# Will this change to a Trainium2 kernel pass its check?

The kernel runs 3 model parts in a row (starcoder3, gmlpb, pe) on the 8 cores of one Trainium2 chip. It is written with Tile and Bass and kept as a source tree under src/, which a build step joins into one file. The check builds it, runs it in the instruction-level simulator with the race detector on, and compares the outputs with a reference. The source before the change passes.

## The change

~~~diff
--- a/src/common/rope.py
+++ b/src/common/rope.py
@@ -1,33 +1,34 @@
 from src.common.banks import half
 from src.common.kit import ALU
-def table(s, raw, loaded, tiles, width, twice, wide, ring, out):
-    dve, pe = s.dve, s.pe
-    i, w = wide.take(dve)
+def tables(s, raws, loaded, tiles, width, twice, wides, ring, outs):
+    dve, pe, act, marks = s.dve, s.pe, s.act, []
     dve.wait(loaded)
-    if twice:
-        parts = [w[:, :, h * width : (h + 1) * width] for h in range(2)]
-    else:
-        v = w.rearrange("p t (h c two) -> p t h c two", h=2, two=2)
-        parts = [v[:, :, h, :, e] for h in range(2) for e in range(2)]
-    for part in parts:
-        mark = dve.mark(dve.e.tensor_copy(part, raw))
-    b, ps = ring.take(pe)
-    pe.wait(mark, s.m["ident"])
-    for t in range(tiles):
-        last = pe.e.transpose(half(ps)[:, t * 128 : (t + 1) * 128], w[:, t], s.c["ident"])
-    done = pe.mark(last)
-    wide.give(i, done)
-    dve.wait(done)
-    mark = dve.mark(dve.e.tensor_copy(out.rearrange("f (p t) -> f t p", t=tiles), half(ps)[:, : tiles * 128].rearrange("f (t p) -> f t p", t=tiles)))
-    ring.give(b, mark)
-    return mark
+    for raw, w in zip(raws, wides):
+        if twice:
+            parts = [w[:, :, h * width : (h + 1) * width] for h in range(2)]
+        else:
+            v = w.rearrange("p t (h c two) -> p t h c two", h=2, two=2)
+            parts = [v[:, :, h, :, e] for h in range(2) for e in range(2)]
+        for part in parts:
+            mark = dve.mark(dve.e.tensor_copy(part, raw))
+        marks.append(mark)
+    for w, out, mark in zip(wides, outs, list(marks)):
+        b, ps = ring.take(pe)
+        pe.wait(mark, s.m["ident"])
+        for t in range(tiles):
+            last = pe.e.transpose(half(ps)[:, t * 128 : (t + 1) * 128], w[:, t], s.c["ident"])
+        act.wait(pe.mark(last))
+        src = half(ps)[:, : tiles * 128].rearrange("f (t p) -> f t p", t=tiles)
+        marks.append(act.mark(act.e.copy(out.rearrange("f (p t) -> f t p", t=tiles), src)))
+        ring.give(b, marks[-1])
+    return marks
 def apply(s, rot, rot_ready, q, ready, cos, sin, tables, out, ring, temps):
     dve, pe, n = s.dve, s.pe, q.shape[1]
     b, ps = ring.take(pe)
     pe.wait(ready, rot_ready)
     turned = pe.mark(pe.e.matmul(ps[:, :n], lhsT=rot, rhs=q, start=True, stop=True))
     i, a = temps[0].take(dve)
-    dve.wait(ready, tables)
+    dve.wait(ready, *tables)
     m1 = dve.mark(dve.e.tensor_tensor(a[:, :n], q, cos, ALU.mult))
     j, c = temps[1].take(dve)
     dve.wait(turned)
--- a/src/pe/mlp.py
+++ b/src/pe/mlp.py
@@ -45,13 +45,12 @@
     bias = (s.c["ones"][96:97, :48], s.rows_c[96:97, :], s.m["ebd"])
     b, ps, mark = fold_halves(s, s.egot[:48], 48, 512, [s.m["egot", 0], s.m["egot", 1]], ring, bias)
     dve.wait(mark, s.m["els_m"], s.m["ex2s"], *s.m["down_over"])
-    halves = [slice(512 * j, 512 * j + 512) for j in range(2)]
-    for j, js in enumerate(halves):
-        marks.append(dve.mark(dve.e.tensor_tensor(s.y2[:, js], ps[64 * j : 64 * j + 48, :], s.elm[:, js], ALU.mult)))
-    ring.give(b, marks[1])
-    for j, js in enumerate(halves):
-        dve.wait(marks[j])
-        marks[j] = dve.mark(dve.e.tensor_tensor(s.y2[:, js], s.y2[:, js], s.ex2s.rearrange("p R f -> p (R f)")[:, js], ALU.add))
     out = s.all2[:, :].rearrange("(i s p) f -> s i p f", s=8, p=16)
+    for j in range(2):
+        js = slice(512 * j, 512 * j + 512)
+        m = dve.mark(dve.e.tensor_tensor(s.y2[:, js], ps[64 * j : 64 * j + 48, :], s.elm[:, js], ALU.mult))
+        dve.wait(m)
+        marks.append(dve.mark(dve.e.tensor_tensor(s.y2[:, js], s.y2[:, js], s.ex2s.rearrange("p R f -> p (R f)")[:, js], ALU.add)))
+    ring.give(b, m)
     s.m["all2"] = s.exchange.to_root("y2", lambda rank: out[rank], s.y2, marks)
 
--- a/src/pe/order.py
+++ b/src/pe/order.py
@@ -29,26 +29,24 @@
             attend.product(s, (u - 5) // 3, mr)
         if 2 <= u < 8:
             attend.turn(s, u - 2, tr)
-        if u in (3, 4):
-            down.own(s, u - 2, 0, 80, B(0), s.act)
-    attend.send(s, [s.m["folded", 1], s.m["folded", 2]])
+    attend.send(s, s.m["part_sent", 1])
     fill(s, 99)
     s.m["down_over"] = [(s.pe, s.pe.n)]
-    down.send_rows(s, 1)
     down.send(s, 4, after=s.m["emixall"])
     for t in range(3):
         out.tile(s, t, B(1, 2))
     out.send_stats(s)
     out.send_x2(s, B(3))
-    down.own(s, 3, 0, 80, B(0), s.act)
-    down.own(s, 4, 0, 80, B(0), s.act)
-    down.send_rows(s, 2)
+    for j in (1, 2, 3):
+        down.own(s, j, 0, 80, B(0, 5), s.act)
+    down.send_rows(s, 1)
     down.send(s, 5, after=s.m["eh2"])
     out.weight_sums(s, B(4))
     mlp.up(s, B(1, 2, 3, 4), lambda: out.statistics(s, [B(6), B(7)]))
     out.send_residual(s)
     mlp.down(s, B(4, 5, 6, 7))
-    down.own(s, 5, 0, 80, B(0), s.act)
-    down.send_rows(s, 3)
+    for j in (4, 5):
+        down.own(s, j, 0, 80, B(0, 5), s.act)
+    down.send_rows(s, 2)
     mlp.own(s, B(1, 2))
 
--- a/src/pe/plan.py
+++ b/src/pe/plan.py
@@ -30,7 +30,7 @@
     s.eraw = [g.take(f"eraw{i}", [128, TILES, 32]) for i in range(2)]
     q = region(s, "G", s.xown_byte, s.xown_byte + 4096)
     r = region(s, "G", s.xown_byte + 8192, s.q_byte)
-    s.ewide = Ring([r.take("ewide0", [128, TILES, 128])])
+    s.ewide = [r.take("ewide0", [128, TILES, 128]), region(s, "A", 30592).take("ewide1", [128, TILES, 128])]
     s.e_rope = [Ring([x.take(f"erope_{n}{i}", [128, T]) for i in range(2)]) for n, x in zip("sab", (q, q, r))]
     s.est, s.egot_st, s.etot = q.take("est", [128, TILES, 2], F32), q.take("egot_st", [128, 8, TILES, 2], F32), q.take("etot", [128, TILES, 2], F32)
     s.etmp = Ring([region(s, "A", 3072 * i).take(f"etmp{i}", [128, 2, T], F32) for i in range(2)])
--- a/src/pe/qkv.py
+++ b/src/pe/qkv.py
@@ -4,8 +4,7 @@
 from src.common.vectors import col
 from src.pe.config import N, SCALE, T, TILES
 def tables(s, ring):
-    for raw, out in zip(s.eraw, (s.ecos, s.esin)):
-        s.m["etables"] = rope.table(s, raw, s.m["etab"], TILES, 32, False, s.ewide, ring, out)
+    s.m["etables"] = rope.tables(s, s.eraw, s.m["etab"], TILES, 32, False, s.ewide, ring, (s.ecos, s.esin))
 def block(s, name, ring):
     pe = s.pe
     i, ps = ring.take(pe)
--- a/src/schedule.py
+++ b/src/schedule.py
@@ -1,7 +1,6 @@
 from contextlib import ExitStack
 from src.common import consts, vectors
 from src.common.banks import Banks
-from src.common.clock import Ring
 from src.common.kit import F32
 from src.common.plan import region
 from src.common.state import State
@@ -35,7 +34,7 @@
     s.eps, s.bq_scaled = g.take("eps", [128, 1], F32), g.take("bq_scaled", [128, 3], F32)
     s.ga, s.ba = g.take("ga", [128, 24]), g.take("ba", [128, 24])
     early = s.early = region(s, "A")
-    s.wide = Ring([early.take(f"wide{i}", [128, 5, 128]) for i in range(2)])
+    s.wide = [early.take(f"wide{i}", [128, 5, 128]) for i in range(2)]
     s.raw_tables = [early.take(n + "_raw", [128, 5, 64]) for n in ("cos", "sin")]
     first.place(s)
     out.place(s)
--- a/src/star/down.py
+++ b/src/star/down.py
@@ -3,15 +3,17 @@
 from src.common.plan import region
 from src.star.config import N, CHUNKS, TILES, D
 GROUPS = ((0, 1), (1, 2), (3, 3))
-ROWS = ((0, 1), (1, 2), (3, 2), (5, 1))
+ROWS = ((0, 1), (1, 3), (4, 2))
 def place(s):
     s.wd = region(s, "B").take("wd", [128, 6, D])
     e = region(s, "E")
     one = e.take("part1", [128, TILES, 1024])
     s.bd80 = region(s, "E").take("bd80", [80, D])
     s.part = [region(s, "E", 10240).take("part0", [128, TILES, 512]), one, e.take("part2", [128, TILES, 1536])]
-    s.got0 = region(s, "G", s.xown_byte).take("got0", [80, 8, 512])
-    s.got = region(s, "D").take("got", [80, 8, 1536])
+    s.got = [region(s, "G", s.xown_byte).take("got0", [80, 8, 512])]
+    s.got += [region(s, "D", 8192 * j).take(f"got{j + 1}", [80, 8, 512]) for j in range(3)]
+    s.got += [region(s, "E").take("got4", [80, 8, 512])]
+    s.got += [region(s, "B", 24576).take("got5", [80, 8, 512])]
     s.y0 = region(s, "C").take("y0", [80, D])
     s.all0 = [s.nc.dram_tensor(f"all0_{r}", [640, 512 * n], s.y0.dtype) for r, (_, n) in enumerate(ROWS)]
 def load(s, after):
@@ -41,23 +43,20 @@
     mark = clock.mark(clock.e.copy(out, ps) if clock is s.act else clock.e.tensor_copy(out, ps))
     ring.give(b, mark)
     s.m.setdefault(("partial", g), {})[j, t] = mark
-def _landing(s, j):
-    at = 512 * ((j - 1) % 3)
-    return s.got[:, :, at : at + 512] if j else s.got0
 def send(s, j, t0=0, n=TILES, after=None):
     g, first = next((i, f) for i, (f, w) in enumerate(GROUPS) if f <= j < f + w)
     at = slice(512 * (j - first), 512 * (j - first) + 512)
     marks = [m for (jj, t), m in s.m["partial", g].items() if jj == j and t0 <= t < t0 + n]
     if (j, t0) == (0, 0):
         marks.append(s.exchange.signal("free", [s.m["residual_sent"], *s.m["h_read"]]))
-    out = _landing(s, j)[16 * t0 : 16 * (t0 + n)]
+    out = s.got[j][16 * t0 : 16 * (t0 + n)]
     mark = s.exchange.scatter(f"dn{j}_{t0}", out, s.part[g][:, t0 : t0 + n, at], "R (S p) i f -> S (i p) R f", [*marks, after])
     s.m.setdefault(("got", j), []).append(mark)
     s.m.setdefault(("part_sent", g), []).append(s.exchange.read)
 def own(s, j, first, last, ring, clock):
     js = slice(j * 512, (j + 1) * 512)
     res = (s.c["ident"][:last, :last], s.x2s.rearrange("p R f -> p (R f)")[:last, js], s.m["x2b"])
-    b, ps, mark = fold(s, _landing(s, j), last, s.m["got", j], ring, [res])
+    b, ps, mark = fold(s, s.got[j], last, s.m["got", j], ring, [res])
     clock.wait(mark)
     out, src = s.y0[first:last, js], ps[first:last]
     done = clock.mark(clock.e.copy(out, src) if clock is s.act else clock.e.tensor_copy(out, src))
--- a/src/star/first.py
+++ b/src/star/first.py
@@ -29,11 +29,13 @@
     s.m["wq"] += [s.stream.load(s.wq[:, k], s.ins[N + "w_q"].rearrange("(p k) n -> p k n", p=128)[:, k])] * 6
 def _load_x(s, t):
     i, slot, free = s.x.open()
-    s.m["x"][t] = (i, slot, s.stream.load(slot, s.ins[N + "x"][t * 128 : (t + 1) * 128, :], free))
+    cuts = (0, D // 2, D) if t == 0 else (0, D)
+    src = s.ins[N + "x"][t * 128 : (t + 1) * 128, :]
+    s.m["x"][t] = (i, slot, [s.stream.load(slot[:, a:b], src[:, a:b], free) for a, b in zip(cuts, cuts[1:])])
 def stats(s, t):
     dve, act, (_, x, loaded), sm = s.dve, s.act, s.m["x"][t], s.ln_small[:, t]
-    dve.wait(loaded)
     for k in range(6):
+        dve.wait(loaded[-1] if k > 2 else loaded[0])
         last = dve.e.bn_stats(sm[:, 6 * k : 6 * k + 6], x[:, k * 512 : (k + 1) * 512])
     dve.wait(dve.mark(last))
     mv = dve.mark(dve.e.bn_aggr(sm[:, 36:38], sm[:, 0:36].rearrange("p (a b) -> p a b", b=6)))
@@ -41,7 +43,7 @@
     s.m["ln_sd", t] = act.mark(act.e.activation(sm[:, 38:39], sm[:, 37:38], ACT.Sqrt, bias=s.eps, scale=1.0))
 def sums_on_act(s, t):
     act, (_, x, loaded), sm = s.act, s.m["x"][t], s.ln_small[:, t]
-    act.wait(loaded)
+    act.wait(*loaded)
     act.wait(act.mark(act.e.activation(s.ln_junk, x, ACT.Copy, accum_out=sm[:, 40:41])))
     s.m["ln_sums"] = act.mark(act.e.activation(s.ln_junk, x, ACT.Square, accum_out=sm[:, 41:42]))
 def stats_from_sums(s, t):
--- a/src/star/order.py
+++ b/src/star/order.py
@@ -43,10 +43,8 @@
             vectors.turn(s, s.turn_ring)
             qkv.scale_bias(s)
         if k == 16:
-            for raw, o in zip(s.raw_tables, (s.cos, s.sin)):
-                s.m["tables"] = rope.table(s, raw, s.m["tables_raw"], 5, 64, True, s.wide, s.turn_ring, o)
+            s.m["tables"] = rope.tables(s, s.raw_tables, s.m["tables_raw"], 5, 64, True, s.wide, s.turn_ring, (s.cos, s.sin))
     out.load(s, s.pid["sp"])
-    up.load(s, 0, 12, [s.m["tables"], s.m["wkv_own"], (s.dve, s.m["xn", 4][1])])
     s.m["rows_gone"] = [(s.dve, s.dve.n), (s.pe, s.pe.n)]
     first.gain(s, 1, 4)
     qkv.send_kv(s, 0, *accs[3], B(3))
@@ -58,7 +56,7 @@
     qkv.send_kv(s, 1, *next(qkv.block(s, 1, None, accs)), accs)
     for part in qkv.block(s, 1, 0, accs):
         pass
-    up.load(s, 12, 24, [s.m["kv_all", 0], s.m["kv_all", 1]])
+    up.load(s, [*s.m["tables"], (s.dve, s.m["xn", 4][1]), s.m["kv_all", 0], s.m["kv_all", 1]])
     qkv.evacuate(s, 1, 0, *part, accs)
     qkv.rotate(s, 1, 0, s.flip_ring)
     qkv.receive_kv(s, 0)
--- a/src/star/up.py
+++ b/src/star/up.py
@@ -6,8 +6,8 @@
     s.wu = region(s, "A").take("wu", [128, 24, 768])
     q = region(s, "G", s.q_byte)
     s.hid = q.take("hid", [128, 6, T])
-def load(s, first, last, after):
-    s.m["wu"] = [*s.m.get("wu", []), *s.stream.slices(s.wu[:, first:last], rows(s.ins[N + "w_up"])[:, first:last], 4, after)]
+def load(s, after):
+    s.m["wu"] = s.stream.slices(s.wu, rows(s.ins[N + "w_up"]), 4, after)
 def block(s, c, m, ring):
     f, n = CHUNKS[c]
     t0, w = f * 128, n * 128
~~~

## Review

The diff puts a second table tile, ewide1, at byte 30592 of region A in src/pe/plan.py, while etmp also lies in A from byte 0. Which tiles does src/pe/plan.py place in regions A, G, q and r, at which offsets, and does any of them cover the bytes of ewide1?

~~~text
$ cat -n src/pe/plan.py | sed -n '1,60p'
1	from src.common import softmax
2	from src.common.clock import Ring
3	from src.common.kit import F32, rows
4	from src.common.plan import region
5	from src.pe.config import N, T, D, TILES
6	def place(s):
7	    f, a, c, b = region(s, "F"), region(s, "A"), region(s, "C", 6144), region(s, "B")
8	    s.ew = {n: f.take("e" + n, [128, k, m]) for n, k, m in (("w_k", 8, 128), ("w_q", 8, 128), ("w_v", 8, 128), ("w_o", 8, 128), ("w_up", 8, 512), ("w_down", 4, D))}
9	    s.all1 = c.take("all1", [128, 4, 512])
10	    s.emixall = c.take("emixall", [128, 8, T])
11	    s.els = c.take("els", [128, 128])
12	    s.ehT, s.eh2, s.ex2s = a.take("ehT", [128, 8, T]), a.take("eh2", [128, 8, T]), a.take("ex2s", [48, 8, 128])
13	    s.eq, s.ek, s.evT = (a.take(n, [128, T]) for n in ("eq", "ek", "evT"))
14	    s.ev = a.take("ev", [128, TILES, 128])
15	    s.exn = Ring([a.take(f"exn{i}", [128, 512]) for i in range(3)])
16	    s.epT = Ring([a.take(f"epT{i}", [128, TILES, T]) for i in range(2)])
17	    s.e_soft = softmax.rings(a, "esm", T)
18	    s.emix, s.ehown = a.take("emix", [128, T]), a.take("ehown", [128, T])
19	    s.ex2, s.exown = a.take("ex2", [128, TILES, 128]), a.take("exown", [128, TILES, 128])
20	    s.ehid = a.take("ehid", [128, 4, T])
21	    s.ehn = Ring([a.take(f"ehn{i}", [128, 128]) for i in range(2)])
22	    s.ejunk = region(s, "F", 24 * 1024 + 1792).take("ejunk", [128, 128])
23	    s.epart, s.egot, s.y2 = b.take("epart", [128, TILES, D]), b.take("egot", [128, 8, D]), b.take("y2", [48, D])
24	    s.elm = region(s, "E", 28672).take("elm", [48, D])
25	    s.ebo = region(s, "F", 24 * 1024 + 1536).take("ebo", [1, 128])
26	    s.all2 = s.nc.dram_tensor("all2", [T, D], s.y2.dtype)
27	    s.out1 = s.nc.dram_tensor("out1", [512, 512], s.y2.dtype)
28	    g = region(s, "G", 2304, 4864)
29	    s.ecos, s.esin = g.take("ecos", [128, T]), g.take("esin", [128, T])
30	    s.eraw = [g.take(f"eraw{i}", [128, TILES, 32]) for i in range(2)]
31	    q = region(s, "G", s.xown_byte, s.xown_byte + 4096)
32	    r = region(s, "G", s.xown_byte + 8192, s.q_byte)
33	    s.ewide = Ring([r.take("ewide0", [128, TILES, 128])])
34	    s.e_rope = [Ring([x.take(f"erope_{n}{i}", [128, T]) for i in range(2)]) for n, x in zip("sab", (q, q, r))]
35	    s.est, s.egot_st, s.etot = q.take("est", [128, TILES, 2], F32), q.take("egot_st", [128, 8, TILES, 2], F32), q.take("etot", [128, TILES, 2], F32)
36	    s.etmp = Ring([region(s, "A", 3072 * i).take(f"etmp{i}", [128, 2, T], F32) for i in range(2)])
37	    s.espread = region(s, "A", 17408).take("espread", [128, 2, T], F32)
38	    s.egb, s.egw, s.evals = q.take("egb", [128, 8, 2]), q.take("egw", [128, 4, 2], F32), q.take("evals", [128, TILES, 2], F32)
39	    s.ehilo, s.erows = q.take("ehilo", [128, TILES, 2, 2]), region(s, "A", 14336).take("erows", [2, 2, T])
40	    s.esmall, s.eln = q.take("esmall", [128, 4, TILES], F32), q.take("eln", [128, TILES, 8], F32)
41	def load_early(s, after):
42	    st, ins = s.stream, s.ins
43	    s.m["etab"] = [st.load(r, ins[N + n].rearrange("(p t) w -> p t w", p=128), after) for n, r in zip(("cos", "sin"), s.eraw)]
44	    s.m["ebo"] = st.load(s.ebo, ins[N + "b_o"].unsqueeze(0))
45	    s.m["ebd"] = st.load(s.rows_c[96:97, :], ins[N + "b_down"].unsqueeze(0))
46	def load(s, names, after):
47	    s.sp.wait(after)
48	    for n in names:
49	        s.m["e", n] = s.stream.slices(s.ew[n], rows(s.ins[N + n]), 8)
50	def load_scale(s, out, name, after):
51	    s.m["e" + name] = s.stream.load(out, s.ins[N + name].partition_broadcast(out.shape[0]), [after])
52	def store_y1(s):
53	    s.m["out1"] = s.stream.load(s.out1[:, :].rearrange("(i p) f -> p i f", p=128), s.all1, [s.m["all1", 0], s.m["all1", 3]])
~~~

src/pe/plan.py lines 12 to 21 fill region A in sequence, and lines 36, 37 and 39 overlay it; the rings of softmax at line 17 leave the tiles behind them without an offset yet. Where are softmax.rings, region, and the constants T, D, TILES defined, and which lines read or write exown, ehown, emix, ex2, ehid and ewide?

~~~text
$ grep -rnE 'def rings|def region|^(T|D|N|TILES|CHUNKS)\b.*=|\be(xown|hown|mix|x2|hid|wide|hn)\b|etables|\.take\(f?.(xown|esm)|def take|xown_byte|q_byte' src
src/pe/config.py:1:N = "pe_"
src/pe/config.py:2:T, D, TILES = 384, 1024, 3
src/pe/mlp.py:24:        mark = act.mark(act.e.activation(s.ehid[:, m], tmp[:, 1], ACT.Gelu_apprx_tanh, bias=s.egw[:, m, 1:2], scale=1.0))
src/pe/mlp.py:26:    s.m["ehid"] = mark
src/pe/mlp.py:32:            pe.wait(s.m["e", "w_down"], s.m["ehid"])
src/pe/mlp.py:34:                last = pe.e.matmul(ps, lhsT=s.ehid[:, k, t * 128 : (t + 1) * 128], rhs=s.ew["w_down"][:, k, j * 512 : (j + 1) * 512], start=k == 0, stop=k == 3)
src/pe/plan.py:18:    s.emix, s.ehown = a.take("emix", [128, T]), a.take("ehown", [128, T])
src/pe/plan.py:19:    s.ex2, s.exown = a.take("ex2", [128, TILES, 128]), a.take("exown", [128, TILES, 128])
src/pe/plan.py:20:    s.ehid = a.take("ehid", [128, 4, T])
src/pe/plan.py:21:    s.ehn = Ring([a.take(f"ehn{i}", [128, 128]) for i in range(2)])
src/pe/plan.py:31:    q = region(s, "G", s.xown_byte, s.xown_byte + 4096)
src/pe/plan.py:32:    r = region(s, "G", s.xown_byte + 8192, s.q_byte)
src/pe/plan.py:33:    s.ewide = Ring([r.take("ewide0", [128, TILES, 128])])
src/pe/plan.py:40:    s.esmall, s.eln = q.take("esmall", [128, 4, TILES], F32), q.take("eln", [128, TILES, 8], F32)
src/pe/enter.py:9:    s.m["exown"] = s.pool.mark(s.pool.e.tensor_copy(s.exown, from_))
src/pe/attend.py:31:    s.m["emix", h] = s.dve.mark(s.dve.e.tensor_copy(s.emix[hs, :], ps[hs, :T]))
src/pe/attend.py:32:    ring.give(b, s.m["emix", h])
src/pe/attend.py:34:    s.m["emixall"] = s.exchange.gather("emix", s.emixall, s.emix, "R p t -> S p R t", [*(s.m["emix", h] for h in (0, 1)), *told])
src/pe/qkv.py:8:        s.m["etables"] = rope.table(s, raw, s.m["etab"], TILES, 32, False, s.ewide, ring, out)
src/pe/qkv.py:30:    done = rope.apply(s, s.c["rot_pair"], s.m["rot_pair"], q, mark, s.ecos, s.esin, s.m["etables"], out, rot_ring, s.e_rope[1:])
src/pe/out.py:15:    slot, d = s.ehn.take(dve)
src/pe/out.py:16:    dve.wait(done, s.m["els_a"], s.m["exown"])
src/pe/out.py:20:    x2 = dve.mark(dve.e.scalar_tensor_tensor(s.ex2[:, t], d, 1.0, s.exown[:, t], ALU.mult, ALU.add, accum_out=s.est[:, t, 0:1]))
src/pe/out.py:21:    s.ehn.give(slot, x2)
src/pe/out.py:22:    act.wait(x2, s.m.get(("ex2", t - 1)))
src/pe/out.py:23:    s.m["ex2", t] = act.mark(act.e.activation(s.ejunk, s.ex2[:, t], ACT.Square, accum_out=s.est[:, t, 1:2]))
src/pe/out.py:25:    s.m["est"] = s.exchange.gather("est", s.egot_st, s.est, "R p i t -> S p R i t", [s.m["ex2", t] for t in range(TILES)])
src/pe/out.py:27:    s.m["ex2s"] = s.exchange.scatter("ex2", s.ex2s, s.ex2, "R (S p) i f -> S (i p) R f", [s.m["ex2", t] for t in range(TILES)])
src/pe/out.py:31:    pe.wait(*(s.m["ex2", t] for t in range(TILES)))
src/pe/out.py:33:        last = pe.e.transpose(half(ps)[:, t * 128 : (t + 1) * 128], s.ex2[:, t], s.c["ident"])
src/pe/out.py:37:    mark = s.dve.mark(s.dve.e.tensor_scalar(s.ehown, half(ps)[:, :T], gain, None, ALU.mult))
src/pe/out.py:39:    s.m["eh2"] = s.exchange.gather("eh", s.eh2, s.ehown, "R p t -> S p R t", [mark])
src/schedule.py:43:    s.q_byte = g.at_ - g.first
src/common/clock.py:30:    def take(self, clock):
src/common/arena.py:24:    def take(self, name, shape, dtype=BF):
src/common/banks.py:11:    def take(self, clock):
src/common/plan.py:12:def region(s, span, first=0, last=None):
src/common/softmax.py:9:def rings(region, name, width):
src/gmlp/config.py:1:N = "gmlpb_"
src/gmlp/plan.py:10:    old = region(s, "G", s.xown_byte)
(48 lines in all)
~~~

The grep placed rings in src/common/softmax.py and named src/pe/enter.py line 9 as the writer and src/pe/out.py lines 16 and 20 as waiter and reader of exown; it did not give the bytes of the softmax tiles. What does the whole of src/pe/enter.py write in region A, and on which engines?

~~~text
$ cat -n src/pe/enter.py | sed -n '1,60p'
1	from src.common import norm
2	from src.common.banks import half
3	from src.common.kit import ALU, ACT
4	from src.common.vectors import col
5	from src.pe.config import N, TILES
6	def own_columns(s, pid):
7	    from_ = s.all1[:, 0:TILES, s.ds((pid % 4) * 128, 128)]
8	    s.pool.wait(s.m["all1", 0], s.m["block1_over"])
9	    s.m["exown"] = s.pool.mark(s.pool.e.tensor_copy(s.exown, from_))
10	def normalise(s, rings):
11	    dve, pe, act = s.dve, s.pe, s.act
12	    dve.wait(s.m["all1", 0], s.m["block1_over"])
13	    for t in range(TILES):
14	        last = dve.e.bn_stats(s.eln[:, t, 0:6], s.all1[:, t])
15	    dve.wait(dve.mark(last))
16	    for t in range(TILES):
17	        last = dve.e.bn_aggr(s.eln[:, t, 6:8], s.eln[:, t, 0:6])
18	    norm.rsqrt(s, s.eln[:, :, 7], s.esmall[:, 0], s.esmall[:, 1], s.esmall[:, 2], [dve.mark(last)])
19	    banks = [r.take(pe) for r in rings]
20	    for t in range(TILES):
21	        slot, xn = s.exn.take(dve)
22	        mark = dve.mark(dve.e.tensor_scalar(xn, s.all1[:, t], s.eln[:, t, 6:7], s.esmall[:, 0, t : t + 1], ALU.subtract, ALU.mult))
23	        pe.wait(mark)
24	        for k in range(4):
25	            last = pe.e.transpose(half(banks[k][1])[:, t * 128 : (t + 1) * 128], xn[:, k * 128 : (k + 1) * 128], s.c["ident"])
26	        done = pe.mark(last)
27	        s.exn.give(slot, done)
28	    act.wait(s.m["block1_over"])
29	    s.m["ehT"] = [None] * 8
30	    for k in range(4):
31	        e = dve if k % 2 else act
32	        e.wait(done)
33	        for kk in (k, k + 4):
34	            out, src, g, b = s.ehT[:, kk], half(banks[k][1])[:, :384], col(s, N + "g_a", kk), col(s, N + "b_a", kk)
35	            ins = act.e.activation(out, src, ACT.Identity, bias=b, scale=g) if e is act else dve.e.tensor_scalar(out, src, g, b, ALU.mult, ALU.add)
36	            s.m["ehT"][kk] = e.mark(ins)
37	        rings[k].give(banks[k][0], s.m["ehT"][k + 4])
~~~

The grep over src/ named src/common/softmax.py line 9 as the definition of rings, called at src/pe/plan.py line 17 with name esm and width T; the tile sizes remain unknown. Which tiles does rings take, of what shape, dtype and ring depth, so that the first byte of emix and the tiles behind it can be summed?

~~~text
$ cat -n src/common/softmax.py | sed -n '1,40p'
1	from src.common.banks import half
2	from src.common.clock import Ring
3	from src.common.kit import BF, F32, ALU, ACT, AX
4	class Rings:
5	    def __init__(self, region, name, width):
6	        self.e = Ring([region.take(f"{name}_e{i}", [128, width]) for i in range(3)])
7	        self.p = Ring([region.take(f"{name}_p{i}", [128, width]) for i in range(3)])
8	        self.c = Ring([region.take(f"{name}_c{i}", [128, 8], F32) for i in range(4)])
9	def rings(region, name, width):
10	    return Rings(region, name, width)
11	def rows(s, b, ps, n, scored, ring, r, last):
12	    dve, act = s.dve, s.act
13	    ci, c = r.c.take(dve)
14	    dve.wait(scored)
15	    m = dve.mark(dve.e.tensor_reduce(c[:, 0:1], ps[:, :n], AX.X, ALU.max, negate=True))
16	    ei, e = r.e.take(act)
17	    act.wait(m)
18	    ex = act.mark(act.e.activation(e[:, :n], ps[:, :n], ACT.Exp, bias=c[:, 0:1], scale=1.0, accum_out=c[:, 1:2]))
19	    ring.give(b, ex)
20	    dve.wait(ex)
21	    inv = dve.mark(dve.e.reciprocal(c[:, 2:3], c[:, 1:2]))
22	    pi, p = r.p.take(last)
23	    last.wait(inv)
24	    done = last.mark(last.e.tensor_scalar(p[:, :n], e[:, :n], c[:, 2:3], None, ALU.mult))
25	    r.e.give(ei, done)
26	    r.c.give(ci, done)
27	    return pi, p, done
28	def turn(s, pi, p, ready, nb, out, ring, clock, r):
29	    b, ps = ring.take(s.pe)
30	    s.pe.wait(ready, s.m["ident"])
31	    for k in range(nb):
32	        last = s.pe.e.transpose(half(ps)[:, k * 128 : (k + 1) * 128], p[:, k * 128 : (k + 1) * 128], s.c["ident"])
33	    done = s.pe.mark(last)
34	    r.p.give(pi, done)
35	    clock.wait(done)
36	    src = half(ps)[:, : nb * 128].rearrange("p (b t) -> p b t", t=128)
37	    ins = clock.e.copy(out, src) if clock is s.act else clock.e.tensor_copy(out, src)
38	    mark = clock.mark(ins)
39	    ring.give(b, mark)
40	    return mark
~~~

The diff hunk in src/pe/order.py shows rows 29 to 54 of the source without the earlier part of the pe order. In src/pe/order.py, where do qkv.tables and the calls of enter stand relative to each other, and which down.own and down.send calls surround the changed lines?

~~~text
$ cat -n src/pe/order.py | sed -n '1,60p'
1	from src.common import consts
2	from src.pe import attend, enter, mlp, out, plan, qkv
3	from src.star import down
4	from src.star.order import fill
5	def run(s):
6	    B = s.banks.ring
7	    consts.build_late(s)
8	    qkv.tables(s, B(1, 2))
9	    fill(s, 3)
10	    enter.own_columns(s, s.pid["pool"])
11	    plan.store_y1(s)
12	    enter.normalise(s, [B(i) for i in (1, 2, 3, 4)])
13	    for j in (1, 2, 3):
14	        down.send(s, j, after=s.m["all1", 0])
15	    big, small = B(1, 2), B(3, 4)
16	    sr, tr, mr = B(6, 7), B(3, 4), B(5)
17	    k, q = qkv.block(s, "w_k", big), qkv.block(s, "w_q", big)
18	    qkv.evacuate(s, "w_k", k, big, small)
19	    v = qkv.block(s, "w_v", big)
20	    qkv.evacuate(s, "w_q", q, big, small)
21	    qkv.evacuate(s, "w_v", v, big, small)
22	    for u in range(9):
23	        if u < 6:
24	            attend.scores(s, u, sr)
25	            attend.soften(s, u, sr)
26	        if u == 1:
27	            qkv.turn_v(s, small)
28	        if u in (5, 8):
29	            attend.product(s, (u - 5) // 3, mr)
30	        if 2 <= u < 8:
31	            attend.turn(s, u - 2, tr)
32	        if u in (3, 4):
33	            down.own(s, u - 2, 0, 80, B(0), s.act)
34	    attend.send(s, [s.m["folded", 1], s.m["folded", 2]])
35	    fill(s, 99)
36	    s.m["down_over"] = [(s.pe, s.pe.n)]
37	    down.send_rows(s, 1)
38	    down.send(s, 4, after=s.m["emixall"])
39	    for t in range(3):
40	        out.tile(s, t, B(1, 2))
41	    out.send_stats(s)
42	    out.send_x2(s, B(3))
43	    down.own(s, 3, 0, 80, B(0), s.act)
44	    down.own(s, 4, 0, 80, B(0), s.act)
45	    down.send_rows(s, 2)
46	    down.send(s, 5, after=s.m["eh2"])
47	    out.weight_sums(s, B(4))
48	    mlp.up(s, B(1, 2, 3, 4), lambda: out.statistics(s, [B(6), B(7)]))
49	    out.send_residual(s)
50	    mlp.down(s, B(4, 5, 6, 7))
51	    down.own(s, 5, 0, 80, B(0), s.act)
52	    down.send_rows(s, 3)
53	    mlp.own(s, B(1, 2))
~~~

src/pe/enter.py writes exown on pool only after block1_over, while qkv.tables stands before it at src/pe/order.py line 8. Sizes put ehown at 30592 if nothing is padded, and wu (24 by 768 from byte 0 of A) reaches over it. Hazards: ewide1 against wu, got4 and got5 against B and E, lost folded waits, renumbered rows. Where are block1_over, wu, folded and their kin set and waited?

~~~text
$ grep -rnE 'block1_over|folded"|part_sent|s\.wu\b|"wu"|"tables"|rows_gone|"rows0?"|send_rows|bd80|region\(s, "[ABE]"|down_over|up_over' src
src/pe/mlp.py:37:            clock.wait(done, *s.m["down_over"])
src/pe/mlp.py:47:    dve.wait(mark, s.m["els_m"], s.m["ex2s"], *s.m["down_over"])
src/pe/order.py:34:    attend.send(s, [s.m["folded", 1], s.m["folded", 2]])
src/pe/order.py:36:    s.m["down_over"] = [(s.pe, s.pe.n)]
src/pe/order.py:37:    down.send_rows(s, 1)
src/pe/order.py:45:    down.send_rows(s, 2)
src/pe/order.py:52:    down.send_rows(s, 3)
src/pe/plan.py:7:    f, a, c, b = region(s, "F"), region(s, "A"), region(s, "C", 6144), region(s, "B")
src/pe/plan.py:24:    s.elm = region(s, "E", 28672).take("elm", [48, D])
src/pe/plan.py:36:    s.etmp = Ring([region(s, "A", 3072 * i).take(f"etmp{i}", [128, 2, T], F32) for i in range(2)])
src/pe/plan.py:37:    s.espread = region(s, "A", 17408).take("espread", [128, 2, T], F32)
src/pe/plan.py:39:    s.ehilo, s.erows = q.take("ehilo", [128, TILES, 2, 2]), region(s, "A", 14336).take("erows", [2, 2, T])
src/pe/enter.py:8:    s.pool.wait(s.m["all1", 0], s.m["block1_over"])
src/pe/enter.py:12:    dve.wait(s.m["all1", 0], s.m["block1_over"])
src/pe/enter.py:28:    act.wait(s.m["block1_over"])
src/schedule.py:37:    early = s.early = region(s, "A")
src/gmlp/pos.py:12:        clock.wait(done, s.m["residual_sent"], s.m["h_read"], s.m["folded", 0])
src/gmlp/order.py:32:            down.send_rows(s, 0)
src/gmlp/order.py:41:    s.m["block1_over"] = [(s.pe, s.pe.n), (s.dve, s.dve.n), (s.act, s.act.n)]
src/gmlp/plan.py:5:    f, c, a = region(s, "F"), region(s, "C", 6144), region(s, "A")
src/gmlp/plan.py:29:def load_second(s, up_over, quiet):
src/gmlp/plan.py:31:    s.sp.wait(*up_over)
src/star/down.py:8:    s.wd = region(s, "B").take("wd", [128, 6, D])
src/star/down.py:9:    e = region(s, "E")
src/star/down.py:11:    s.bd80 = region(s, "E").take("bd80", [80, D])
src/star/down.py:12:    s.part = [region(s, "E", 10240).take("part0", [128, TILES, 512]), one, e.take("part2", [128, TILES, 1536])]
src/star/down.py:18:    s.m["bd80"] = s.stream.load(s.bd80, s.ins[N + "b_down"].partition_broadcast(80), after)
src/star/down.py:25:    s.dve.wait(s.m["x2s"], s.m["bd80"])
src/star/down.py:26:    s.m["x2b"] = s.dve.mark(s.dve.e.tensor_tensor(x, x, s.bd80, ALU.add))
src/star/down.py:38:    over = (s.m["mixall_read"], s.m.get("x2b"), s.m["part_sent", 0] if g == 2 else None)
src/star/down.py:56:    s.m.setdefault(("part_sent", g), []).append(s.exchange.read)
src/star/down.py:65:    s.m["folded", j] = mark
src/star/down.py:67:def send_rows(s, r):
src/star/first.py:7:    f, b, d = region(s, "F"), region(s, "B"), region(s, "D")
src/star/order.py:47:                s.m["tables"] = rope.table(s, raw, s.m["tables_raw"], 5, 64, True, s.wide, s.turn_ring, o)
src/star/order.py:49:    up.load(s, 0, 12, [s.m["tables"], s.m["wkv_own"], (s.dve, s.m["xn", 4][1])])
src/star/order.py:50:    s.m["rows_gone"] = [(s.dve, s.dve.n), (s.pe, s.pe.n)]
src/star/order.py:130:    up_over = [(s.pe, s.pe.n), (s.act, s.act.n)]
src/star/order.py:134:    gplan.load_second(s, up_over, s.m["got", 0])
src/star/order.py:135:    eplan.load_early(s, up_over)
(48 lines in all)
~~~

src/star/order.py line 135 passes up_over, which is PE and ACT, to load_early, so the etab wait likely closes wu. block1_over is set at src/gmlp/order.py line 41 over PE, DVE and ACT, and qkv.tables does not wait for it; src/gmlp/plan.py line 5 opens region A too. Which gmlp tile covers bytes 30592 to 31360 of A, and what is loaded there?

~~~text
$ cat -n src/gmlp/plan.py | sed -n '1,60p'
1	from src.common.kit import BF, F32, rows
2	from src.common.plan import region
3	from src.gmlp.config import N
4	def place(s):
5	    f, c, a = region(s, "F"), region(s, "C", 6144), region(s, "A")
6	    s.win = [f.take("win0", [128, 4, 3072]), a.take("win1", [128, 4, 3072])]
7	    s.wout = [c.take("wout0", [128, 12, 512]), a.take("wout1", [128, 12, 512])]
8	    d = region(s, "D")
9	    s.wpos_raw = d.take("wpos_raw", [128, 4, 512])
10	    old = region(s, "G", s.xown_byte)
11	    s.posT = [old.take(f"posT{b}", [128, 4, 512]) for b in (0, 1)]
12	    s.gX = d.take("gX", [64, 512], F32)
13	    s.gxn, s.ghT = d.take("gxn", [64, 512]), d.take("ghT", [128, 4, 64])
14	    s.uv = d.take("uv", [128, 1536])
15	    s.sv, s.mixed = d.take("sv", [128, 4, 192]), d.take("mixed", [128, 4, 192])
16	    s.gate, s.gpT = d.take("gate", [64, 8, 192]), d.take("gpT", [128, 12, 64])
17	    s.gs = [d.take(f"gs{b}", [128, 192]) for b in (0, 1)]
18	    s.bs = [d.take(f"bs{b}", [128, 192]) for b in (0, 1)]
19	    s.rows_a, s.rows_c = d.take("rows_a", [128, 1024]), region(s, "D", 28672).take("rows_c", [128, 1024])
20	    s.y1 = region(s, "D", 27648).take("y1", [64, 512])
21	    s.gsm, s.gtmp = d.take("gsm", [128, 48], F32), d.take("gtmp", [64, 512], F32)
22	    s.bin_rows, s.bout_rows = [s.rows_a, s.rows_c], [s.rows_a[96:97, :512], s.rows_a[96:97, 512:]]
23	def load_first(s, after):
24	    st, ins = s.stream, s.ins
25	    s.m["win", 0] = st.slices(s.win[0], rows(ins[N + "w_in0"]), 1, after)
26	    s.m["wout", 0] = st.slices(s.wout[0], rows(ins[N + "w_out0"]), 6)
27	def _rows(s, out, b):
28	    return [s.stream.load(out[32 * i : 32 * i + 1, :], b[i * 1024 : (i + 1) * 1024].unsqueeze(0)) for i in range(3)]
29	def load_second(s, up_over, quiet):
30	    st, ins = s.stream, s.ins
31	    s.sp.wait(*up_over)
32	    s.m["bin", 0] = _rows(s, s.rows_a, ins[N + "b_in0"])
33	    s.sp.wait(*quiet)
34	    s.m["wpos", 0] = st.load(s.wpos_raw, rows(ins[N + "w_pos0"]))
35	    s.m["bout"] = [st.load(s.bout_rows[b], ins[N + f"b_out{b}"].unsqueeze(0)) for b in (0, 1)]
36	    s.m["gsbs"] = []
37	    for b in (0, 1):
38	        s.m["gsbs"] += [st.load(s.gs[b], ins[N + f"g_s{b}"].partition_broadcast(128)), st.load(s.bs[b], ins[N + f"b_s{b}"].partition_broadcast(128))]
39	    load_win1(s, (0, 1), None)
40	def load_win1(s, ks, after):
41	    s.sp.wait(after)
42	    w = rows(s.ins[N + "w_in1"])
43	    for k in ks:
44	        s.m.setdefault(("win", 1), []).append(s.stream.load(s.win[1][:, k : k + 1], w[:, k : k + 1]))
45	def load_rest1(s):
46	    s.m["bin", 1] = _rows(s, s.rows_c, s.ins[N + "b_in1"])
47	    s.m["wpos", 1] = s.stream.load(s.wpos_raw, rows(s.ins[N + "w_pos1"]), s.m["pos_turned", 0])
48	    s.m["wout", 1] = s.stream.slices(s.wout[1], rows(s.ins[N + "w_out1"]), 6)
~~~

src/gmlp/plan.py lines 6 and 7 put win1 in bytes 0 to 24576 of A (4 x 3072 x 2) and wout1 behind it to 36864 (12 x 512 x 2), so ewide1 lies on wout1. What in src/gmlp/order.py reads wout1 last, and does the DVE wait for that before qkv.tables?

~~~text
$ cat -n src/gmlp/order.py | sed -n '1,60p'
1	from src.gmlp import enter, gate, plan, pos
2	from src.pe import plan as eplan
3	from src.star import down
4	from src.star.order import fill
5	def run(s):
6	    ring, big = s.banks.ring(1, 2), s.banks.ring(3, 4)
7	    x, ready = s.y0[:64, :512], list(s.m["y0", 0])
8	    for b in (0, 1):
9	        enter.norm_in(s, b, x, ready)
10	        fill(s, 2)
11	        if b == 0:
12	            down.own(s, 0, 64, 80, s.down_ring, s.act)
13	        enter.turn(s, b, ring)
14	        enter.project(s, b, big)
15	        if b == 0:
16	            win0_over = (s.pe, s.pe.n)
17	        pos.turn(s, b, ring, s.act)
18	        enter.send_side(s, b)
19	        if b == 0:
20	            plan.load_win1(s, (2,), s.m["sv"])
21	        else:
22	            eplan.load(s, ("w_o",), s.m["sv"])
23	        fill(s, 4 if b else 3)
24	        gate.mix(s, b, big)
25	        if b == 0:
26	            plan.load_win1(s, (3,), s.m["gate"])
27	            plan.load_rest1(s)
28	        fill(s, 2)
29	        out = (s.gX, s.y1)[b]
30	        ready = [gate.leave(s, b, ring, x, out)]
31	        if b == 0:
32	            down.send_rows(s, 0)
33	            s.sp.wait(win0_over, (s.pe, s.pe.n))
34	            eplan.load(s, ("w_k", "w_q"), None)
35	        x = out
36	    eplan.load(s, ("w_v",), s.m["gate"])
37	    gate.send(s, ready[0])
38	    eplan.load(s, ("w_up", "w_down"), s.m["all1", 0])
39	    eplan.load_scale(s, s.els, "ls_a", None)
40	    eplan.load_scale(s, s.elm, "ls_m", None)
41	    s.m["block1_over"] = [(s.pe, s.pe.n), (s.dve, s.dve.n), (s.act, s.act.n)]
~~~

src/gmlp/order.py lines 30, 37 and 41 show gate.leave of block 1, then weight loads and gate.send, before block1_over; the reader of wout1 and any DVE wait on it did not stand there. Which lines of src/gmlp/gate.py read wout, and on which engine, with which wait, does leave finish y1?

~~~text
$ grep -rnE 'def leave|def send|def mix|s\.wout|"wout"|"win"|s\.win\b|pe\.mark|dve\.wait|dve\.mark|act\.wait|clock\.wait|return|done|matmul|s\.y1' src/gmlp/gate.py
5:def mix(s, b, ring):
8:    dve.wait(s.m["sv"], *s.m["gsbs"])
9:    dve.wait(dve.mark(dve.e.tensor_tensor(s.sv, s.sv, s.gs[b].unsqueeze(1).to_broadcast(full), ALU.mult)))
10:    ready = dve.mark(dve.e.tensor_tensor(s.sv, s.sv, s.bs[b].unsqueeze(1).to_broadcast(full), ALU.add))
18:                last = pe.e.matmul(o, lhsT=s.posT[b][:, r, p * 128 : (p + 1) * 128], rhs=s.sv[:, r], start=r == 0, stop=r == 3)
19:        done = pe.mark(last)
21:        clock.wait(done, *s.m.get("mixed_free", []))
27:                mark = dve.mark(dve.e.tensor_scalar(s.mixed[:, p], o, bias, None, ALU.add))
32:def leave(s, b, ring, x, out):
35:    dve.wait(s.m["gate"], s.m["gelu"])
38:        mark = dve.mark(dve.e.tensor_tensor(u[:, c], u[:, c], gate[:, c], ALU.mult))
43:        done = pe.mark(last)
44:        act.wait(done)
47:    s.m["uv_free"] = [done, s.m["v_sent"]]
49:    pe.wait(s.m["wout", b], s.m["bout"])
50:    pe.e.matmul(ps[:P, :], lhsT=s.c["ones"][96:97, :P], rhs=s.bout_rows[b], start=True, stop=False)
54:        last = pe.e.matmul(o, lhsT=s.gpT[:, k], rhs=s.wout[b][:, k], start=k == 1, stop=k >= 10)
55:    done = pe.mark(last)
56:    dve.wait(done)
57:    dve.wait(dve.mark(dve.e.tensor_tensor(s.gtmp, ps[:P, :], x, ALU.add)))
58:    mark = dve.mark(dve.e.tensor_tensor(out, s.gtmp, ps[P:, :], ALU.add))
60:    return mark
61:def send(s, ready):
63:        out, in_ = s.all1[:, first : first + n], s.y1[16 * first : 16 * (first + n)]
~~~

src/gmlp/gate.py lines 49 to 56 close ewide1 over wout1: the DVE waits for the PE mark behind the last wout matmul, ahead of qkv.tables on the same engine. The star side remains open: who consumes tables as a list, wu as the list of one up.load call, x marks, all0 and ROWS with one row group less, s.wide as a plain list, and the removed s.got0?

~~~text
$ grep -rnE '\bROWS\b|all0\b|s\.wide\b|m\["tables"\]|"wu"|\.wu\b|m\["x"\]|got0|_landing|def slices|rope\.(table|apply)|turn_ring =|"free"|"y0"|\("rows|loaded|s\.got\b|range\(4\).*down' src
src/pe/qkv.py:8:        s.m["etables"] = rope.table(s, raw, s.m["etab"], TILES, 32, False, s.ewide, ring, out)
src/pe/qkv.py:30:    done = rope.apply(s, s.c["rot_pair"], s.m["rot_pair"], q, mark, s.ecos, s.esin, s.m["etables"], out, rot_ring, s.e_rope[1:])
src/schedule.py:38:    s.wide = Ring([early.take(f"wide{i}", [128, 5, 128]) for i in range(2)])
src/schedule.py:53:    shown = {"all2": s.all2, "out1": s.out1, **{("all0", r): t for r, t in enumerate(s.all0)}}
src/schedule.py:62:    for r, (f, n) in enumerate(down.ROWS):
src/schedule.py:63:        nc.sync.dma_start(out=outs[0][:, f * 512 : (f + n) * 512], in_=s.all0[r][:, :])
src/common/stream.py:15:    def slices(self, out, in_, step, after=()):
src/common/rope.py:3:def table(s, raw, loaded, tiles, width, twice, wide, ring, out):
src/common/rope.py:6:    dve.wait(loaded)
src/build.py:83:        """scopes: the local names of the enclosing functions; top: whether n runs when the module is loaded."""
src/build.py:175:    def needs(a, b, seen):  # whether loading a needs b loaded first
src/gmlp/order.py:7:    x, ready = s.y0[:64, :512], list(s.m["y0", 0])
src/gmlp/plan.py:19:    s.rows_a, s.rows_c = d.take("rows_a", [128, 1024]), region(s, "D", 28672).take("rows_c", [128, 1024])
src/star/down.py:6:ROWS = ((0, 1), (1, 2), (3, 2), (5, 1))
src/star/down.py:13:    s.got0 = region(s, "G", s.xown_byte).take("got0", [80, 8, 512])
src/star/down.py:14:    s.got = region(s, "D").take("got", [80, 8, 1536])
src/star/down.py:15:    s.y0 = region(s, "C").take("y0", [80, D])
src/star/down.py:16:    s.all0 = [s.nc.dram_tensor(f"all0_{r}", [640, 512 * n], s.y0.dtype) for r, (_, n) in enumerate(ROWS)]
src/star/down.py:44:def _landing(s, j):
src/star/down.py:46:    return s.got[:, :, at : at + 512] if j else s.got0
src/star/down.py:52:        marks.append(s.exchange.signal("free", [s.m["residual_sent"], *s.m["h_read"]]))
src/star/down.py:53:    out = _landing(s, j)[16 * t0 : 16 * (t0 + n)]
src/star/down.py:60:    b, ps, mark = fold(s, _landing(s, j), last, s.m["got", j], ring, [res])
src/star/down.py:66:    s.m["y0", j] = [*s.m.get(("y0", j), []), done]
src/star/down.py:68:    f, w = ROWS[r]
src/star/down.py:69:    out = s.all0[r][:, :].rearrange("(i s p) f -> s i p f", s=8, p=16)
src/star/down.py:70:    ready = [s.m["y0", j] for j in range(f, f + w)]
src/star/down.py:71:    s.m["all0", r] = s.exchange.to_root(f"y0_{r}", lambda rank: out[rank], s.y0[:, f * 512 : (f + w) * 512], ready)
src/star/first.py:15:    s.m["x"], s.m["wq"] = {}, []
src/star/first.py:32:    s.m["x"][t] = (i, slot, s.stream.load(slot, s.ins[N + "x"][t * 128 : (t + 1) * 128, :], free))
src/star/first.py:34:    dve, act, (_, x, loaded), sm = s.dve, s.act, s.m["x"][t], s.ln_small[:, t]
src/star/first.py:35:    dve.wait(loaded)
src/star/first.py:43:    act, (_, x, loaded), sm = s.act, s.m["x"][t], s.ln_small[:, t]
src/star/first.py:44:    act.wait(loaded)
src/star/first.py:55:    dve, (i, x, _), sm = s.dve, s.m["x"][t], s.ln_small[:, t]
src/star/first.py:62:    i, x, _ = s.m["x"][t]
src/star/order.py:17:    s.turn_ring = B(5, 6, 7)
src/star/order.py:47:                s.m["tables"] = rope.table(s, raw, s.m["tables_raw"], 5, 64, True, s.wide, s.turn_ring, o)
src/star/order.py:49:    up.load(s, 0, 12, [s.m["tables"], s.m["wkv_own"], (s.dve, s.m["xn", 4][1])])
src/star/up.py:6:    s.wu = region(s, "A").take("wu", [128, 24, 768])
(44 lines in all)
~~~

The grep closed all0: src/schedule.py lines 53 and 62 follow ROWS. Lines of src/star/up.py on wu were cut off, and src/star/order.py line 49 shows that the new up.load drops wkv_own. Which tiles lie in A before wu, what do wkv_own, xn, kv_all and rows_gone mark, and who waits for them?

~~~text
$ grep -rnE 'wkv|kv_all|rows_gone|s\.early|early\.take|region\(s, "[ABDE]"|"wu"|s\.wu\b|m\["xn"|tables\b|[abd]\.take\(' src/star
src/star/down.py:8:    s.wd = region(s, "B").take("wd", [128, 6, D])
src/star/down.py:9:    e = region(s, "E")
src/star/down.py:11:    s.bd80 = region(s, "E").take("bd80", [80, D])
src/star/down.py:12:    s.part = [region(s, "E", 10240).take("part0", [128, TILES, 512]), one, e.take("part2", [128, TILES, 1536])]
src/star/down.py:14:    s.got = region(s, "D").take("got", [80, 8, 1536])
src/star/first.py:7:    f, b, d = region(s, "F"), region(s, "B"), region(s, "D")
src/star/first.py:9:    s.wq = b.take("wq", [128, 24, 384])
src/star/first.py:10:    s.wk, s.wv = s.early.take("wk", [128, 24, 32]), s.early.take("wv", [128, 24, 32])
src/star/first.py:11:    s.hT = (d.take("hTa", [128, 24, 384]), d.take("hTb", [128, 24, 256]))
src/star/first.py:12:    s.ln_junk = region(s, "D", 18432).take("ln_junk", [128, D])
src/star/first.py:13:    s.ln_small = s.early.take("ln_small", [128, TILES, 44], F32)
src/star/first.py:19:    s.m["wkv"] = [s.stream.load(t, by_partition(n)) for t, n in ((s.wk, "w_k"), (s.wv, "w_v"))]
src/star/first.py:60:        s.m["xn", t] = dve.mark(dve.e.tensor_scalar(c, c, sm[:, 36:37], sm[:, 39:40], ALU.subtract, ALU.mult))
src/star/first.py:64:        last = _turn(s, t, piece, x.rearrange("p (q k) -> p k q", k=24), s.m["xn", t])
src/star/norm2.py:15:    s.h2 = region(s, "D").take("h2", [128, TILES, 8, 3, 128])
src/star/order.py:46:            for raw, o in zip(s.raw_tables, (s.cos, s.sin)):
src/star/order.py:47:                s.m["tables"] = rope.table(s, raw, s.m["tables_raw"], 5, 64, True, s.wide, s.turn_ring, o)
src/star/order.py:49:    up.load(s, 0, 12, [s.m["tables"], s.m["wkv_own"], (s.dve, s.m["xn", 4][1])])
src/star/order.py:50:    s.m["rows_gone"] = [(s.dve, s.dve.n), (s.pe, s.pe.n)]
src/star/order.py:61:    up.load(s, 12, 24, [s.m["kv_all", 0], s.m["kv_all", 1]])
src/star/order.py:81:    for t, n in zip(s.raw_tables, ("cos", "sin")):
src/star/up.py:6:    s.wu = region(s, "A").take("wu", [128, 24, 768])
src/star/up.py:10:    s.m["wu"] = [*s.m.get("wu", []), *s.stream.slices(s.wu[:, first:last], rows(s.ins[N + "w_up"])[:, first:last], 4, after)]
src/star/up.py:18:        pe.wait(s.m["wu"][k])
src/star/up.py:19:        last = pe.e.matmul(ps[:, :w], lhsT=s.wu[:, k, m * 128 : (m + 1) * 128], rhs=s.h2[:, f : f + n, k // 3, k % 3], start=k == 0, stop=k == 23)
src/star/attend.py:11:    e = region(s, "E")
src/star/attend.py:33:            e.wait(s.m["rows_gone"])
src/star/qkv.py:15:    c = region(s, "B", 18432)
src/star/qkv.py:16:    s.wkv_own = c.take("wkv_own", [128, 24, 64])
src/star/qkv.py:18:    s.kv_all = [c.take(f"kv_all{p}", [128, 2, 2, n // 2]) for p, (_, n) in enumerate(PASSES)]
src/star/qkv.py:20:    s.dve.wait(*s.m["wkv"])
src/star/qkv.py:22:        s.m["wkv_own"] = s.dve.mark(s.dve.e.tensor_copy(s.wkv_own[:, :, 32 * i : 32 * i + 32], w))
src/star/qkv.py:25:    w = s.wkv_own[:, k]
src/star/qkv.py:31:    pe.wait(s.m["h", p][k], s.m["wkv_own"], s.m["wq"][k])
src/star/qkv.py:61:        return [(s.kv_all[p][to, v, h], s.kv_own[p][64 * h + 32 * v : 64 * h + 32 * v + 32, :]) for v in range(2) for h in range(2)]
src/star/qkv.py:62:    s.m["kv_all", p] = s.exchange.to_group(f"kv{p}", parts_of, [mark])
src/star/qkv.py:66:    act.wait(s.m["kv_all", p], s.m["vec"])
src/star/qkv.py:67:    whole = s.kv_all[p].rearrange("p v h t -> p v (h t)")
src/star/qkv.py:83:    turned = rope.apply(s, s.c["rot_half"], s.m["rot_half"], q[:, :n], mark, s.cos[:, t0 : t0 + n], s.sin[:, t0 : t0 + n], s.m["tables"], out, ring, [s.rope_a, s.rope_b])
~~~

src/star/qkv.py lines 20 to 31 and 62 close wkv_own: kv_all is sent from PE results that wait for its DVE copy. Open is what attend.send now waits for: part_sent of group 1, set from exchange.read at src/star/down.py line 56, with dn3 issued between. How is exchange.read formed, and can increments of dn3 or other transfers meet that count?

~~~text
$ grep -rnE 'def (scatter|gather|to_root|to_group|signal|_?send|_?issue|wait|mark|load)|\.read\b|then_inc|semaphore|wait_ge|class |self\.(sem|sent|count|n|local|remote|got)\b' src/common
src/common/clock.py:1:class Count:
src/common/clock.py:3:        self.name, self.sem, self.n = name, tc.alloc_semaphore(name), 0
src/common/clock.py:5:        ins.then_inc(self.sem, by)
src/common/clock.py:8:        self.n += by
src/common/clock.py:9:        return (self, self.n)
src/common/clock.py:10:class Clock(Count):
src/common/clock.py:14:    def wait(self, *marks):
src/common/clock.py:23:                self.e.wait_ge(count.sem, n)
src/common/clock.py:25:    def mark(self, ins):
src/common/clock.py:27:class Ring:
src/common/clock.py:29:        self.slots, self.credit, self.n = slots, [[] for _ in slots], 0
src/common/clock.py:35:        i = self.n % len(self.slots)
src/common/clock.py:36:        self.n += 1
src/common/arena.py:4:class Arena:
src/common/arena.py:21:class Region:
src/common/banks.py:2:class Banks:
src/common/banks.py:8:class BankRing:
src/common/banks.py:10:        self.banks, self.ids, self.n = banks, ids, 0
src/common/banks.py:12:        i = self.ids[self.n % len(self.ids)]
src/common/banks.py:13:        self.n += 1
src/common/stream.py:3:class Stream:
src/common/stream.py:5:        self.sp, self.n = sp, 0
src/common/stream.py:8:    def load(self, out, in_, after=()):
src/common/stream.py:9:        lane = self.n % RING
src/common/stream.py:13:        self.n += 1
src/common/state.py:6:class State:
src/common/vectors.py:12:def load(s):
src/common/exchange.py:6:class Exchange:
src/common/exchange.py:8:        self.tc, self.pool, self.n = tc, pool, 0
src/common/exchange.py:12:        i = self.n % LANES
src/common/exchange.py:13:        self.n += 1
src/common/exchange.py:16:    def _send(self, name, out, in_, after, sizes, **form):
src/common/exchange.py:18:        barrier = {} if self.n else dict(bir_kernel_barrier=ALL)
src/common/exchange.py:22:        self.last[i] = self.read = lane.expect(self.pool.e.remote_dma_broadcast_local_sem_inc)
src/common/exchange.py:24:    def signal(self, name, after=()):
src/common/exchange.py:31:    def gather(self, name, out, in_, pattern, after=(), **sizes):
src/common/exchange.py:33:    def scatter(self, name, out, in_, pattern, after=(), **sizes):
src/common/exchange.py:35:    def to_root(self, name, out_of, in_, after=()):
src/common/exchange.py:37:    def to_group(self, name, parts_of, after=()):
src/common/exchange.py:58:                self.pool.e.nop().then_inc(lane.sem, most - engines)
(43 lines in all)
~~~

The grep showed exchange.read set at src/common/exchange.py line 22 from one lane's expected count, lanes rotating at lines 12 and 13; the line that would hold a lane until its last transfer ends was not shown, so that point is likely closed by self.last but remains unread. Does the check agree that the aliases and the replaced waits are all ordered?

## Verdict

1. The change moves the copies that fill the rope tables to ACT, puts ewide1 in A, gives got1 to got5 separate places, regroups rows, and merges the wu loads.
2. ewide1 weighs most. src/pe/plan.py sizes, unpadded, put ehown at 30592 and ewide1 on the same bytes; exown begins at 32128, clear of it. Earlier, wout1 (24576 to 36864) lies there. src/gmlp/gate.py lines 54 to 56 make the DVE wait for the last wout matmul before qkv.tables runs on the DVE. wu is covered by etab, loaded after up_over. ehown is written from a later PE transpose.
3. wu lost wkv_own. src/star/qkv.py lines 20 to 31 and 62 likely let kv_all imply it; 4-row slices give the same loads (3 + 3 = 6). ACT table marks follow the PE transposes.
4. got4 lies over bd80 and the front of part1. emixall now follows part_sent 1 on each core; x2b guards part1 at down.py line 38. got5 starts at 24576 behind y2 (6144 + 16384 + 2048) on wd; eh2 follows fill(s, 99) in PE order.
5. all0 follows ROWS in src/schedule.py lines 53 and 62.
6. Open: the body of the exchange lanes was not read, so part_sent meeting a foreign increment is weighed as unlikely, since src/common/exchange.py line 22 keeps a last mark per lane. The E and D tenants outside the printed lines, and the stream lanes that the extra x load shifts, are likewise likely harmless. The kernel likely passes.

Forecast: passes.

## The check

~~~text
tile_stack_starcoder3_gmlpb_pe.py: 39 modules, 1702 lines
Relative error of output 0 in the simulator: 5.228e-03
Relative error of output 1 in the simulator: 7.730e-03
Relative error of output 2 in the simulator: 8.410e-03
1 passed
~~~

## What the pass rests on

The check passed, so the offset of ewide1 is safe as it stands; the trace rested on unpadded sizes. The grep had placed the region class in src/common/arena.py at line 21 and its take at line 24. Does take pad or align each tile, so that ehown really begins at 30592 and exown at 32128?

~~~text
$ cat -n src/common/arena.py | sed -n '1,45p'
1	from src.common.kit import BF, F32, KB
2	SBUF_BYTES = 206 * KB
3	WIDTH = {BF: 2, F32: 4}
4	class Arena:
5	    def __init__(self, nc, stack):
6	        self.nc, self.placed, self.names = nc, [], set()
7	        self.start = (nc.sbuf_base + 31) // 32 * 32
8	        self.slab = stack.enter_context(nc.sbuf_tensor("slab", [128, SBUF_BYTES // 2], BF))
9	        assert nc.sbuf_base >= self.start + SBUF_BYTES
10	        self.banks = [stack.enter_context(nc.psum_tensor(f"bank{i}", [128, 512], F32)) for i in range(8)]
11	    def at(self, name, byte, shape, dtype=BF):
12	        n = WIDTH[dtype]
13	        for s in shape[1:]:
14	            n *= s
15	        assert byte % 32 == 0 and byte + n <= SBUF_BYTES, (name, byte, n)
16	        assert name not in self.names, name
17	        self.names.add(name)
18	        t = self.nc.alloc_sbuf_tensor_at(name, list(shape), dtype, offset=self.start + byte)
19	        self.placed.append(t)
20	        return t[tuple(slice(None) for _ in shape)]
21	class Region:
22	    def __init__(self, arena, first, last):
23	        self.arena, self.first, self.last, self.at_ = arena, first, last, first
24	    def take(self, name, shape, dtype=BF):
25	        n = WIDTH[dtype]
26	        for s in shape[1:]:
27	            n *= s
28	        t = self.arena.at(name, self.at_, shape, dtype)
29	        self.at_ += (n + 31) // 32 * 32
30	        assert self.at_ <= self.last, (name, self.at_, self.last)
31	        return t
32	    def reset(self):
33	        self.at_ = self.first
~~~

src/common/arena.py line 29 rounds each tile to 32 bytes, and every size summed is such a multiple, so ehown is at 30592 and exown at 32128. Moving ewide1 onto exown would put a pool write against it. What do gate.leave and gate.send give to all1, and does it make the pool wait for anything after qkv.tables?

~~~text
$ cat -n src/gmlp/gate.py | sed -n '32,75p'
32	def leave(s, b, ring, x, out):
33	    dve, pe, act = s.dve, s.pe, s.act
34	    u, gate, thirds = s.uv[:P, :], s.gate.rearrange("p R f -> p (R f)"), []
35	    dve.wait(s.m["gate"], s.m["gelu"])
36	    for j in range(3):
37	        c = slice(512 * j, 512 * j + 512)
38	        mark = dve.mark(dve.e.tensor_tensor(u[:, c], u[:, c], gate[:, c], ALU.mult))
39	        i, ps = ring.take(pe)
40	        pe.wait(mark)
41	        for k in range(4):
42	            last = pe.e.transpose(half(ps)[:, k * 64 : (k + 1) * 64], u[:, (4 * j + k) * 128 : (4 * j + k + 1) * 128], s.c["ident"][:P, :P])
43	        done = pe.mark(last)
44	        act.wait(done)
45	        thirds.append(act.mark(act.e.copy(s.gpT[:, 4 * j : 4 * j + 4], half(ps)[:, :256].rearrange("p (k t) -> p k t", k=4))))
46	        ring.give(i, thirds[-1])
47	    s.m["uv_free"] = [done, s.m["v_sent"]]
48	    i, ps = ring.take(pe)
49	    pe.wait(s.m["wout", b], s.m["bout"])
50	    pe.e.matmul(ps[:P, :], lhsT=s.c["ones"][96:97, :P], rhs=s.bout_rows[b], start=True, stop=False)
51	    for k in range(12):
52	        pe.wait(thirds[k // 4])
53	        o = ps[64 * (k % 2) : 64 * (k % 2) + 64, :]
54	        last = pe.e.matmul(o, lhsT=s.gpT[:, k], rhs=s.wout[b][:, k], start=k == 1, stop=k >= 10)
55	    done = pe.mark(last)
56	    dve.wait(done)
57	    dve.wait(dve.mark(dve.e.tensor_tensor(s.gtmp, ps[:P, :], x, ALU.add)))
58	    mark = dve.mark(dve.e.tensor_tensor(out, s.gtmp, ps[P:, :], ALU.add))
59	    ring.give(i, mark)
60	    return mark
61	def send(s, ready):
62	    for first, n in ((0, 3), (3, 1)):
63	        out, in_ = s.all1[:, first : first + n], s.y1[16 * first : 16 * (first + n)]
64	        s.m["all1", first] = s.exchange.gather(f"y1_{first}", out, in_, "R (i p) f -> S (R p) i f", [ready], p=16)
~~~

src/common/clock.py line 14 was shown as the wait of an engine, with wait_ge at line 23. The pool waits at src/pe/enter.py line 8 for block1_over, whose DVE count predates the tables. Do clock marks count strictly, so that the pool's wait cannot reach a later DVE or PE instruction of qkv.tables?

~~~text
$ cat -n src/common/clock.py | sed -n '1,45p'
1	class Count:
2	    def __init__(self, tc, name):
3	        self.name, self.sem, self.n = name, tc.alloc_semaphore(name), 0
4	    def add(self, ins, by=1):
5	        ins.then_inc(self.sem, by)
6	        return self.expect(by)
7	    def expect(self, by):
8	        self.n += by
9	        return (self, self.n)
10	class Clock(Count):
11	    def __init__(self, tc, engine, name):
12	        super().__init__(tc, name)
13	        self.e, self.seen = engine, {}
14	    def wait(self, *marks):
15	        for mark in marks:
16	            if mark is None:
17	                continue
18	            if isinstance(mark, list):
19	                self.wait(*mark)
20	                continue
21	            count, n = mark
22	            if self.seen.get(count.name, 0) < n:
23	                self.e.wait_ge(count.sem, n)
24	                self.seen[count.name] = n
25	    def mark(self, ins):
26	        return self.add(ins)
27	class Ring:
28	    def __init__(self, slots):
29	        self.slots, self.credit, self.n = slots, [[] for _ in slots], 0
30	    def take(self, clock):
31	        i, slot, marks = self.open()
32	        clock.wait(*marks)
33	        return i, slot
34	    def open(self):
35	        i = self.n % len(self.slots)
36	        self.n += 1
37	        marks, self.credit[i] = self.credit[i], None
38	        assert marks is not None, "the slot's last readers come later in the program"
39	        return i, self.slots[i], marks
40	    def give(self, i, *marks):
41	        self.credit[i] = [*(self.credit[i] or []), *marks]
~~~

src/gmlp/gate.py lines 61 to 64 hand the gather of all1 only the mark of y1, and src/common/clock.py lines 21 to 24 wait until a count is at least the marked number, so src/pe/enter.py line 8 orders the pool after gmlp and not after qkv.tables. With ewide1 moved from the bytes of ehown to those of exown, does the race detector report the pool write?

The offset 30592 puts ewide1 on ehown, which the DVE writes after later PE work. At 32128 it lies on exown, which the pool writes at src/pe/enter.py line 9 after waiting for all1 and block1_over. Both marks predate qkv.tables, so nothing orders that write against the DVE copies into ewide1 or the PE transposes out of it. The kernel should fail as a data race, with values likely intact since the gather of all1 takes longer.

~~~diff
--- a/src/pe/plan.py
+++ b/src/pe/plan.py
@@ -30,7 +30,7 @@
     s.eraw = [g.take(f"eraw{i}", [128, TILES, 32]) for i in range(2)]
     q = region(s, "G", s.xown_byte, s.xown_byte + 4096)
     r = region(s, "G", s.xown_byte + 8192, s.q_byte)
-    s.ewide = [r.take("ewide0", [128, TILES, 128]), region(s, "A", 30592).take("ewide1", [128, TILES, 128])]
+    s.ewide = [r.take("ewide0", [128, TILES, 128]), region(s, "A", 32128).take("ewide1", [128, TILES, 128])]
     s.e_rope = [Ring([x.take(f"erope_{n}{i}", [128, T]) for i in range(2)]) for n, x in zip("sab", (q, q, r))]
     s.est, s.egot_st, s.etot = q.take("est", [128, TILES, 2], F32), q.take("egot_st", [128, 8, TILES, 2], F32), q.take("etot", [128, TILES, 2], F32)
     s.etmp = Ring([region(s, "A", 3072 * i).take(f"etmp{i}", [128, 2, T], F32) for i in range(2)])
~~~

The build should succeed and the simulator should stop with a RaceCondition from the race detector between the pool copy into exown and a DVE or PE access of ewide1 in region A.

~~~text
tile_stack_starcoder3_gmlpb_pe.py: 39 modules, 1702 lines
E   concourse.bass_interp.WorkerRaceCondition: Worker process crashed during simulation: 1 (exit code 1), 4 (exit code 1), 6 (exit code 1), 7 (exit code 1), 8 (exit code 1)
E   Worker 1 raised bass_rust.RaceCondition: Single-core race (core 0)
E   WRITE(timed_kernel/exown_267) without proper synchronization with prior op READ(timed_kernel/ewide1_282) which is PE instruction #1240, but this WRITE is only synchronized with PE instructions through #1236.
E   Prior Instruction I-22102 :  PE Matmult wait:S[dve]>=281 out=[dt.bfloat16@bank2_set:[[1024, 128], [1, 128]]] in=[dt.bfloat16@timed_kernel/ident_102_set:[[128, 128], [1, 128]], dt.bfloat16@timed_kernel/ewide1_282_set:[[384, 128], [1, 128]]] start_tensor_calc=True stop_tensor_calc=True is_transpose=True tile_size=(128, 128) tile_position=(0, 0)  layer=timed_kernel
E   Current Instruction I-22134 :  PL TensorCopy out=[dt.bfloat16@timed_kernel/exown_267_set:[[384, 128], [1, 384]]] in=[dt.bfloat16@timed_kernel/all1_239_set:R[Pool_tmp_28295][[2048, 128], [512, 3], [1, 128]]]  update:S[pool]++1 layer=timed_kernel
E   Prior READ AP: PhysicalAccessPattern(ap=[[384, 128], [1, 128]], offset=0, dtype=dt.bfloat16, dynamic_ap_info=None, memref='timed_kernel/ewide1_282', memsetref='timed_kernel/ewide1_282_set', shape_register=None, bass_ap=None)
E   Current WRITE AP: PhysicalAccessPattern(ap=[[384, 128], [1, 384]], offset=0, dtype=dt.bfloat16, dynamic_ap_info=None, memref='timed_kernel/exown_267', memsetref='timed_kernel/exown_267_set', shape_register=None, bass_ap=None)
E   Shadow view of prior READ:1852
E   Shadow view of current WRITE:1877
E   Prior Instruction Traceback:
E     File "test_sim_stack_starcoder3_gmlpb_pe.py", line 1161, in test_tile_stack_starcoder3_gmlpb_pe
E       _rtest()
E     File "test_sim_stack_starcoder3_gmlpb_pe.py", line 867, in test_tile_stack_starcoder3_gmlpb_pe
E       _ret = tile_stack_starcoder3_gmlpb_pe_kernel(tc, ins, outs)
E     File "src/main.py:17, in tile_stack_starcoder3_gmlpb_pe_kernel
E       schedule__run(tc, {k: whole(v) for k, v in ins.items()}, [whole(o) for o in outs])
E     File "src/schedule.py:25, in schedule__run
E       pe_order__run(s)
E     File "src/pe/order.py:8, in pe_order__run
E       pe_qkv__tables(s, B(1, 2))
E     File "src/pe/qkv.py:7, in pe_qkv__tables
E       s.m["etables"] = common_rope__tables(s, s.eraw, s.m["etab"], pe_config__TILES, 32, False, s.ewide, ring, (s.ecos, s.esin))
E     File "src/common/rope.py:19, in common_rope__tables
E       last = pe.e.transpose(common_banks__half(ps)[:, t * 128 : (t + 1) * 128], w[:, t], s.c["ident"])
E   Current Instruction Traceback:
E     File "test_sim_stack_starcoder3_gmlpb_pe.py", line 1161, in test_tile_stack_starcoder3_gmlpb_pe
E       _rtest()
E     File "test_sim_stack_starcoder3_gmlpb_pe.py", line 867, in test_tile_stack_starcoder3_gmlpb_pe
E       _ret = tile_stack_starcoder3_gmlpb_pe_kernel(tc, ins, outs)
E     File "src/main.py:17, in tile_stack_starcoder3_gmlpb_pe_kernel
E       schedule__run(tc, {k: whole(v) for k, v in ins.items()}, [whole(o) for o in outs])
E     File "src/schedule.py:25, in schedule__run
E       pe_order__run(s)
E     File "src/pe/order.py:10, in pe_order__run
E       pe_enter__own_columns(s, s.pid["pool"])
E     File "src/pe/enter.py:9, in pe_enter__own_columns
E       s.m["exown"] = s.pool.mark(s.pool.e.tensor_copy(s.exown, from_))
E   caused by RuntimeError: in instruction I-22134: OpDebugInfo(OpDebugInfoData { op_name: None, tensorizer_id: None, filename: Some("tile_stack_starcoder3_gmlpb_pe.py"), lineno: Some(1379), bass_funcname: Some("pe_enter__own_columns"), kernel_name: Some("test_tile_stack_starcoder3_gmlpb_pe:timed_kernel"), 
E   (The other workers' errors are in this exception's `raised`, and on stderr.)
1 failed
~~~

## Why

In src/pe/plan.py, ewide1 at byte 30592 of region A lies on the bytes of ehown, and earlier of wout1. Lines 55 and 56 of src/gmlp/gate.py make the DVE wait for the last wout matmul before it fills ewide1. The DVE writes ehown (src/pe/out.py line 37) behind the PE transposes of line 33, which come after those of qkv.tables.

The changed kernel passed. With ewide1 at 32128, on exown, the detector reported a RaceCondition: the pool's write was synchronized with PE instructions through #1236, while the read of ewide1 was #1240. That run tests the offset alone; it does not isolate the folded waits, got4, got5 or the wu load.

In these runs, ewide1 raced on the bytes of exown, which the pool writes on marks set before qkv.tables, and held on those of ehown.

Read before the verdict: src/pe/plan.py:1-60, src/pe/enter.py:1-60, src/common/softmax.py:1-40, src/pe/order.py:1-60, src/gmlp/plan.py:1-60, src/gmlp/order.py:1-60.
